# Will this change to a Trainium2 kernel pass its check?

The kernel runs 3 model parts in a row (sdxl, openelm, qwen317) on the 8 cores of one Trainium2 chip. It is written with Tile and Bass and kept as a source tree under src/, which a build step joins into one file. The check builds it, runs it in the instruction-level simulator with the race detector on, and compares the outputs with a reference. The source before the change passes.

## The change

~~~diff
--- a/src/sdxl/cross.py
+++ b/src/sdxl/cross.py
@@ -14,7 +14,7 @@
     for i in range(BLOCKS):
         inst = pe.eng.transpose(view[:, i, :], t["ckH"][:, 128 * i:128 * i + 128], t["ident"][:, :])
     n = pe.did(inst)
-    warm(s, 3, "rows")
+    warm(s, 6, "rows")
     return lambda: act.take(pe, n, t["ckT"][:], view)
 class Groups:
     def __init__(self, s):
@@ -71,45 +71,40 @@
         return lane, lane.take(s.pe, s.pe.did(inst), t["cmT"][:, cols, :], mp[:, 0:n, :])
 def attend(s):
     t, pe, act, dve, g = s.k.t, s.pe, s.act, s.dve, Groups(s)
-    q = g.queries(0, act), g.queries(1, dve)
+    own, theirs = t.pair_of("cross", "next"), t.pair_of("cross", "theirs")
+    q = [g.queries(0, act), g.queries(1, dve)]
+    s.ready(pe, pe.n, t["h2Sa"], t["h2Sb"])
     g.scores(0, q[0])
     g.softmax(0)
     g.scores(1, q[1])
     g.softmax(1)
-    sums, theirs = t.pair_of("cross", "next"), t.pair_of("cross", "theirs")
-    warm(s, 3, "cross")
-    q = [g.queries(2, dve)]
-    normed = [g.normalize(0)]
-    q.append(g.queries(3, dve))
+    q += g.queries(2, dve), g.queries(3, dve)
     s.ready(pe, pe.n, t["s_wcq"])
-    g.scores(2, q[0])
-    put = [g.turn(0, normed[0], act)]
-    g.scores(3, q[1])
-    normed.append(g.normalize(1))
-    g.softmax(2)
-    g.softmax(3)
-    put.append(g.turn(1, normed[1], dve))
-    w = lambda i: t["s_wco"][:, i % BLOCKS, :]
-    mix = lambda i: t["cmT"][:, i, :]
-    mixed = g.mix(0, put[0], dve), g.mix(1, put[1], dve)
-    normed += g.normalize(2), g.normalize(3)
-    for each, part, last in zip(mixed, (range(0, 3), range(3, 5)), (False, True)):
-        pe.wait(*each)
-        project(s, sums, mix, w, part, first=False, last=False)
-        if not last:
-            put.append(g.turn(2, normed[2], act))
-            put.append(g.turn(3, normed[3], dve))
+    for i in (2, 3):
+        g.scores(i, q[i])
+        g.softmax(i)
+    warm(s, 2, "cross")
+    normed = {i: g.normalize(i) for i in (0, 2, 3)}
+    put = {2: g.turn(2, normed[2], act), 3: g.turn(3, normed[3], dve)}
+    normed[1] = g.normalize(1)
     mixed = g.mix(2, put[2], act), g.mix(3, put[3], dve)
+    put |= {0: g.turn(0, normed[0], act), 1: g.turn(1, normed[1], dve)}
+    mix, w = (lambda i: t["cmT"][:, i, :]), (lambda i: t["s_wco"][:, i % BLOCKS, :])
     for each in mixed:
         pe.wait(*each)
     counts = project(s, theirs, mix, w, range(BLOCKS, 2 * BLOCKS))
     for b, lane in enumerate((act, dve)):
         out = t[f"coS{b}"]
         s.ready(lane, lane.take(pe, counts[b], out[:], theirs[:, b, 0:320]), out)
+    for i in range(2):
+        pe.wait(*mixed[i])
+    for each in [g.mix(0, put[0], act), g.mix(1, put[1], dve)]:
+        pe.wait(*each)
+    project(s, own, mix, w, range(BLOCKS), first=False, last=False)
 def run(k):
     with section(k, "cross") as s:
         attend(s)
-        s.finished(s.pe, "h2Sa", "h2Sb", "h2Ra", "h2Rb", "ckT", "cqT", "cP", "cPT", "cmT", "cvH", "s_wco", "ident", *k.pair)
+        s.finished(s.pe, "h2Ra", "h2Rb", "ckT", "cqT", "cP", "cPT", "cmT", "cvH", "s_wco", "ident", *k.pair)
         s.seal(s.act, s.dve)
         s.finished(s.act, "stc", "cP", "cPT", "cmT", "cqT", "epsc", *k.pair)
         s.finished(s.dve, "stc", "cP", "cPT", "cmT", "cqT", *k.pair)
--- a/src/sdxl/plan.py
+++ b/src/sdxl/plan.py
@@ -7,7 +7,7 @@
     "rows": [("sums", (0, 1), ()), ("spread", (2, 3, 4, 5), ()), ("vectors", (7,), ()), ("small", (2,), ("spread",)),
              ("turned", (3, 2), ("spread", "small")), ("keys_turned", (7,), ("vectors",)), ("next", (4, 5), ("spread",)), ("spare", (6,), ())],
     "cross": [("next", (4, 5), ()), ("queries", (6, 7, 6, 7), ()), ("spare", (3,), ()), ("scores", (0, 1, 2, 3), ("spare",)),
-              ("turned", (0, 1, 2, 3), ("scores",)), ("mixed", (6, 7, 6, 7), ("queries",)), ("theirs", (0, 1), ("turned",))],
+              ("turned", (0, 1, 2, 3), ("scores",)), ("mixed", (6, 7, 6, 7), ("queries",)), ("theirs", (2, 3), ("turned",))],
     "ffn": [("spare", (7,), ()), ("ring", tuple(range(8)), ("spare",))],
     "sum": [("sums", (6, 7), ()), ("spare", (4,), ())],
 }
--- a/src/sdxl/rows.py
+++ b/src/sdxl/rows.py
@@ -46,7 +46,7 @@
         n = add_partial(s, sums)
         def ahead():
             add_partial(s, again, last=False)
-            warm(s, 1, "rows")
+            warm(s, 3, "rows")
         norm(s, sums, n, 0, t["c_xn"], (t["h2Sa"], t["h2Sb"]), ahead=ahead, beside=lambda: cross.turn_keys(s, copied))
         s.finished(s.pe, "opR0", "opR1", "sumF", "xr", "turnX", "rows6", "lanes2", "ident", "pair2", "ckH", "c_xn", "stl", "vstage1", *k.pair)
         s.seal(s.act, s.dve)
~~~

## Review

The change reorders the attend function of src/sdxl/cross.py, moves the theirs banks in src/sdxl/plan.py and drops h2Sa and h2Sb from a later finished list. What do the full lines of src/sdxl/cross.py do in queries, scores, softmax, normalize, turn and mix?

~~~text
$ cat -n src/sdxl/cross.py | sed -n '1,80p'
1	from src.common.arena import BF16
2	from src.common.exchange import to_sibling
3	from src.common.fold import project
4	from src.common.order import section
5	from src.common.softmax import divide, exponentials, minus_max
6	from src.common.warm import warm
7	from src.sdxl.config import BLOCKS, ROWS_SENT, SCALE
8	GROUPS = ((0, 0, 3), (0, 3, 2), (1, 0, 3), (1, 3, 2))
9	TILES = [kk for piece in (ROWS_SENT[0] + ROWS_SENT[1], ROWS_SENT[2]) for kk in piece]
10	def turn_keys(s, free):
11	    t, pe, act = s.k.t, s.pe, s.act
12	    pe.wait(s.dve, free)
13	    view = t.bank("rows", "keys_turned").bitcast(BF16).rearrange("p (k n) -> p k n", k=8)[:, 0:BLOCKS, :]
14	    for i in range(BLOCKS):
15	        inst = pe.eng.transpose(view[:, i, :], t["ckH"][:, 128 * i:128 * i + 128], t["ident"][:, :])
16	    n = pe.did(inst)
17	    warm(s, 3, "rows")
18	    return lambda: act.take(pe, n, t["ckT"][:], view)
19	class Groups:
20	    def __init__(self, s):
21	        self.s, st = s, s.k.t["stc"]
22	        self.nmax, self.tot, self.inv = st[:, 0:10], st[:, 10:20], st[:, 20:30]
23	        self.scored, self.exps = {}, {}
24	    def blocks(self, g):
25	        side, first, n = GROUPS[g]
26	        return slice(BLOCKS * side + first, BLOCKS * side + first + n)
27	    def rows(self, side, kk):
28	        c, j = kk // 5, kk % 5
29	        return self.s.k.t[("h2S", "h2R")[side] + "ab"[j // 3]][:, c, j % 3, :]
30	    def queries(self, g, lane):
31	        s, t, (side, first, n) = self.s, self.s.k.t, GROUPS[g]
32	        ps = t.bank("cross", "queries", g).rearrange("p (b n) -> p b n", b=8)
33	        for b in range(n):
34	            for kk in TILES:
35	                col = 128 * (first + b)
36	                inst = s.pe.eng.matmul(ps[:, b, :], t["s_wcq"][:, kk, col:col + 128], self.rows(side, kk), start=kk == TILES[0], stop=kk == TILES[-1])
37	        return lane, lane.take(s.pe, s.pe.did(inst), t["cqT"][:, self.blocks(g), :], ps[:, 0:n, :], SCALE)
38	    def scores(self, g, ready):
39	        s, t, (_, first, n) = self.s, self.s.k.t, GROUPS[g]
40	        s.pe.wait(*ready)
41	        ps, at = t.bank("cross", "scores", g).rearrange("p (b n) -> p b n", b=4), self.blocks(g).start
42	        for b in range(n):
43	            for p in range(2):
44	                rows = slice(64 * p, 64 * p + 64)
45	                inst = s.pe.eng.matmul(ps[rows, b, :], t["cqT"][rows, at + b, :], t["ckT"][rows, first + b, :], start=True, stop=True)
46	        self.scored[g] = ps, s.pe.did(inst)
47	    def softmax(self, g):
48	        t, (_, _, n), cols = self.s.k.t, GROUPS[g], self.blocks(g)
49	        ps, m = self.scored[g]
50	        m = minus_max(self.s, m, ps[:, 0:n, :], self.nmax[:, cols])
51	        self.exps[g] = exponentials(self.s, m, [ps[:, b, :] for b in range(n)], [t["cP"][:, b, :] for b in range(cols.start, cols.stop)],
52	                                    self.nmax[:, cols], self.tot[:, cols])
53	    def normalize(self, g):
54	        t, cols = self.s.k.t, self.blocks(g)
55	        return self.s.dve, divide(self.s, self.exps[g], [t["cP"][:, b, :] for b in range(cols.start, cols.stop)], self.tot[:, cols], self.inv[:, cols])
56	    def turn(self, g, ready, lane):
57	        s, t, n, cols = self.s, self.s.k.t, GROUPS[g][2], self.blocks(g)
58	        s.pe.wait(*ready)
59	        pt = t.bank("cross", "turned", g).bitcast(BF16).rearrange("p (b n) -> p b n", b=8)
60	        for b in range(n):
61	            inst = s.pe.eng.transpose(pt[:, b, :], t["cP"][:, cols.start + b, :], t["ident"][:, :])
62	        return lane, lane.take(s.pe, s.pe.did(inst), t["cPT"][:, cols, :], pt[:, 0:n, :])
63	    def mix(self, g, ready, lane):
64	        s, t, (_, first, n), cols = self.s, self.s.k.t, GROUPS[g], self.blocks(g)
65	        s.pe.wait(*ready)
66	        mp = t.bank("cross", "mixed", g).rearrange("p (b n) -> p b n", b=8)
67	        for b in range(n):
68	            for p in range(2):
69	                col = 128 * (first + b) + 64 * p
70	                inst = s.pe.eng.matmul(mp[64 * p:64 * p + 64, b, :], t["cvH"][:, col:col + 64], t["cPT"][:, cols.start + b, 64 * p:64 * p + 64], start=True, stop=True)
71	        return lane, lane.take(s.pe, s.pe.did(inst), t["cmT"][:, cols, :], mp[:, 0:n, :])
72	def attend(s):
73	    t, pe, act, dve, g = s.k.t, s.pe, s.act, s.dve, Groups(s)
74	    q = g.queries(0, act), g.queries(1, dve)
75	    g.scores(0, q[0])
76	    g.softmax(0)
77	    g.scores(1, q[1])
78	    g.softmax(1)
79	    sums, theirs = t.pair_of("cross", "next"), t.pair_of("cross", "theirs")
80	    warm(s, 3, "cross")
~~~

Those lines showed that turn reads cP and writes cPT through a turned bank, and mix writes the queries-shaped mixed bank. What do the remaining lines of attend and run do with sums, theirs and the finished lists?

~~~text
$ cat -n src/sdxl/cross.py | sed -n '80,130p'
80	    warm(s, 3, "cross")
81	    q = [g.queries(2, dve)]
82	    normed = [g.normalize(0)]
83	    q.append(g.queries(3, dve))
84	    s.ready(pe, pe.n, t["s_wcq"])
85	    g.scores(2, q[0])
86	    put = [g.turn(0, normed[0], act)]
87	    g.scores(3, q[1])
88	    normed.append(g.normalize(1))
89	    g.softmax(2)
90	    g.softmax(3)
91	    put.append(g.turn(1, normed[1], dve))
92	    w = lambda i: t["s_wco"][:, i % BLOCKS, :]
93	    mix = lambda i: t["cmT"][:, i, :]
94	    mixed = g.mix(0, put[0], dve), g.mix(1, put[1], dve)
95	    normed += g.normalize(2), g.normalize(3)
96	    for each, part, last in zip(mixed, (range(0, 3), range(3, 5)), (False, True)):
97	        pe.wait(*each)
98	        project(s, sums, mix, w, part, first=False, last=False)
99	        if not last:
100	            put.append(g.turn(2, normed[2], act))
101	            put.append(g.turn(3, normed[3], dve))
102	    mixed = g.mix(2, put[2], act), g.mix(3, put[3], dve)
103	    for each in mixed:
104	        pe.wait(*each)
105	    counts = project(s, theirs, mix, w, range(BLOCKS, 2 * BLOCKS))
106	    for b, lane in enumerate((act, dve)):
107	        out = t[f"coS{b}"]
108	        s.ready(lane, lane.take(pe, counts[b], out[:], theirs[:, b, 0:320]), out)
109	def run(k):
110	    with section(k, "cross") as s:
111	        attend(s)
112	        s.finished(s.pe, "h2Sa", "h2Sb", "h2Ra", "h2Rb", "ckT", "cqT", "cP", "cPT", "cmT", "cvH", "s_wco", "ident", *k.pair)
113	        s.seal(s.act, s.dve)
114	        s.finished(s.act, "stc", "cP", "cPT", "cmT", "cqT", "epsc", *k.pair)
115	        s.finished(s.dve, "stc", "cP", "cPT", "cmT", "cqT", *k.pair)
116	def exchange_rows(k):
117	    to_sibling(k, [(k.t["h2R" + x], k.t["h2S" + x]) for x in "ab"])
118	def exchange_sums(k):
119	    to_sibling(k, [(k.t[f"coR{b}"], k.t[f"coS{b}"]) for b in range(2)])
~~~

The previous lines gave the group steps of src/sdxl/cross.py but not the order helpers they use. What do ready, finished, seal, take, did and wait do in src/common/order.py, and what do they count?

~~~text
$ cat -n src/common/order.py | sed -n '1,80p'
1	from contextlib import contextmanager
2	from concourse import mybir
3	class Lane:
4	    def __init__(self, name, eng, sem):
5	        self.name, self.eng, self.sem = name, eng, sem
6	        self.start()
7	    def start(self):
8	        self.n, self.seen = 0, {}
9	    def did(self, inst):
10	        inst.then_inc(self.sem, 1)
11	        self.n += 1
12	        return self.n
13	    def wait(self, lane, n=None):
14	        n = lane.n if n is None else n
15	        if self.seen.get(lane.name, 0) < n:
16	            self.eng.wait_ge(lane.sem, n)
17	            self.seen[lane.name] = n
18	    def copy(self, out, src, scale=None):
19	        if self.name == "act":
20	            return self.did(self.eng.copy(out, src) if scale is None else self.eng.activation(out, src, mybir.ActivationFunctionType.Copy, scale=scale))
21	        if scale is None:
22	            return self.did(self.eng.tensor_copy(out, src))
23	        return self.did(self.eng.tensor_scalar(out=out, in0=src, scalar1=scale, scalar2=None, op0=mybir.AluOpType.mult))
24	    def take(self, pe, n, out, src, scale=None):
25	        self.wait(pe, n)
26	        return self.copy(out, src, scale)
27	class Section:
28	    def __init__(self, k, done):
29	        self.k, self.done, self.last, self.sealed = k, done, [], []
30	        self.pe, self.act, self.dve, self.pool = (k.lanes[n] for n in ("pe", "act", "dve", "pool"))
31	        for lane in k.lanes.values():
32	            lane.start()
33	    def ready(self, lane, n, *tensors):
34	        self.done.setdefault((lane.sem, n), []).extend(t[:] for t in tensors)
35	    def finished(self, lane, *tensors):
36	        self.last.append((lane, [self.k.t[t] if isinstance(t, str) else t for t in tensors]))
37	    def early(self, lane, *parts):
38	        for part in parts:
39	            if lane.name == "act":
40	                lane.did(lane.eng.copy(part, self.k.t["epsc"][0:part.shape[0], 0:1]))
41	            else:
42	                lane.did(lane.eng.memset(part, 0.0))
43	        lane.wait(lane)
44	    def touch(self, bank, *tensors):
45	        for t in tensors:
46	            col = self.k.t[t][:, 0, 0:1]
47	            self.pe.eng.matmul(bank[0:1, 0:1], col, col, start=True, stop=True)
48	    def seal(self, *lanes):
49	        self.sealed += lanes
50	    def close(self):
51	        for lane in self.sealed:
52	            mark = self.k.t["seal_" + lane.name]
53	            lane.did(lane.eng.copy(mark[:], self.k.t["epsc"][0:1, 0:1]) if lane.name == "act" else lane.eng.memset(mark[:], 0.0))
54	            self.finished(lane, mark)
55	        for lane, tensors in self.last:
56	            self.ready(lane, lane.n, *tensors)
57	@contextmanager
58	def section(k, name):
59	    done = {}
60	    with k.tc.tile_critical(name=name, done=done):
61	        s = Section(k, done)
62	        yield s
63	        s.close()
~~~

The previous lines did not show where the cross banks lie or when they are free. What do the bank plans and tile lifetimes in src/sdxl/plan.py say of cross, rows and ffn?

~~~text
$ cat -n src/sdxl/plan.py | sed -n '1,80p'
1	from src.common.arena import F32, BF16
2	BANKS = {
3	    "ln1": [("turned", (0, 1, 2), ()), ("vectors", (7,), ()), ("spare", (6,), ())],
4	    "qkv": [("spare", (6,), ()), ("k", (4, 5), ()), ("v", (7, 0), ()), ("q", (1, 2), ()), ("last", (3,), ()), ("mem", (4, 5), ("k",))],
5	    "attn": [("scores", (0, 1), ()), ("turned", (2, 3), ()), ("mixed", (4, 4, 4), ()), ("spare", (7,), ()), ("product", (6,), ()),
6	             ("out0", (5, 7, 6), ("product", "spare")), ("out1", (0, 1, 3, 2), ("scores", "turned")), ("idle", (4,), ("mixed",))],
7	    "rows": [("sums", (0, 1), ()), ("spread", (2, 3, 4, 5), ()), ("vectors", (7,), ()), ("small", (2,), ("spread",)),
8	             ("turned", (3, 2), ("spread", "small")), ("keys_turned", (7,), ("vectors",)), ("next", (4, 5), ("spread",)), ("spare", (6,), ())],
9	    "cross": [("next", (4, 5), ()), ("queries", (6, 7, 6, 7), ()), ("spare", (3,), ()), ("scores", (0, 1, 2, 3), ("spare",)),
10	              ("turned", (0, 1, 2, 3), ("scores",)), ("mixed", (6, 7, 6, 7), ("queries",)), ("theirs", (0, 1), ("turned",))],
11	    "ffn": [("spare", (7,), ()), ("ring", tuple(range(8)), ("spare",))],
12	    "sum": [("sums", (6, 7), ()), ("spare", (4,), ())],
13	}
14	REGIONS = [
15	    ("s_wq", 0, [128, 10, 320], BF16, "setup", "s_self"),
16	    ("s_wk", 6400, [128, 10, 320], BF16, "setup", "s_self"),
17	    ("s_wv", 12800, [128, 10, 320], BF16, "setup", "s_self"),
18	    ("s_wckv", 19200, [128, 2, 16, 160], BF16, "setup", "s_self"),
19	    ("s_wo", 29440, [128, 3, 1280], BF16, "setup", "s_self"),
20	    ("opS0", 47360, [128, 1280], BF16, "s_self", "s_mix"),
21	    *((f"opS1{c}", 49920 + 1280 * i, [128, 640], BF16, "s_self", "s_mix") for i, c in enumerate("ab")),
22	    ("s_wcq", 60160, [128, 10, 640], BF16, "setup", "s_rows"),
23	    ("s_wco", 72960, [128, 5, 1280], BF16, "setup", "s_rows"),
24	    ("s_wg", 0, [128, 10, 640], BF16, "s_mix", "s_ffn"),
25	    ("s_wu", 12800, [128, 10, 640], BF16, "s_mix", "s_ffn"),
26	    ("s_wdn", 111360, [128, 5, 1280], BF16, "s_mix", "s_ffn"),
27	    ("stl", 132352, [128, 20], F32, "s_rows", "s_rows"),
28	    ("resid", 133376, [128, 640], F32, "s_oproj", "end"),
29	    ("rows6", 166912, [2, 6, 640], BF16, "setup", "s_rows"),
30	    ("row_down", 135936, [2, 640], BF16, "setup", "e_in"),
31	    ("norm4", 161792, [128, 4, 640], BF16, "s_rows", "s_rows"),
32	    ("xg", 199680, [128, 640], F32, "s_rows", "s_rows"),
33	    *((f"opR{m}", 37120 + 2560 * m, [128, 1280], BF16, "s_self", "s_oproj") for m in range(2)),
34	    ("ckR", 141312, [128, 8, 160], BF16, "s_self", "s_rows"),
35	    ("cvR", 143872, [128, 8, 160], BF16, "s_self", "s_rows"),
36	    ("h3Ra", 146432, [128, 8, 192], BF16, "s_ag", "s_ffn"),
37	    ("h3Rb", 149504, [128, 8, 192], BF16, "s_ag", "s_ffn"),
38	    ("h3Rc", 152576, [128, 8, 256], BF16, "s_ag", "s_ffn"),
39	    ("rsRa", 156672, [128, 3840], BF16, "s_rs", "e_in"),
40	    ("rsRb", 164352, [128, 1280], BF16, "s_rs", "e_in"),
41	    ("y0R", 166912, [128, 8, 640], BF16, "s_ffn", "end"),
42	    *((f"x{j}", 156672 + 2560 * j, [128, 1280], BF16, "setup", "s_self") for j in range(2)),
43	    *((f"xn{j}", 161792 + 2560 * j, [128, 1280], BF16, "s_self", "s_self") for j in range(2)),
44	    ("st1", 132608, [128, 64], F32, "s_self", "s_self"),
45	    ("st2", 132864, [128, 30], F32, "s_self", "s_self"),
46	    ("hT", 177152, [128, 10, 256], BF16, "s_self", "s_self"),
47	    *((name, a, [128, 2, 256], BF16, "s_self", "s_self") for name, a in (("qT", 187392), ("kTo", 188928), ("kTr", 190464))),
48	    *((name, a, [64, 256], BF16, "s_self", "s_self") for name, a in (("qT2", 188416), ("kTo2", 189952), ("kTr2", 191488))),
49	    ("vo", 192000, [128, 2, 320], BF16, "s_self", "s_self"),
50	    ("vr", 193280, [128, 2, 320], BF16, "s_self", "s_self"),
51	    ("P", 194560, [128, 4, 512], BF16, "s_self", "s_self"),
52	    ("PT", 198656, [128, 3, 4, 256], BF16, "s_self", "s_self"),
53	    ("mixS", 52480, [128, 3, 256], BF16, "setup", "s_self"),
54	    ("xr", 204800, [128, 640], BF16, "setup", "s_oproj"),
55	    ("mem", 111360, [128, 2048], BF16, "setup", "s_self"),
56	    ("memT", 115456, [128, 16, 128], BF16, "s_self", "s_self"),
57	    ("ckvS", 146432, [128, 320], BF16, "s_self", "s_mix"),
58	    ("ckT", 179712, [128, 5, 128], BF16, "s_rows", "s_rows"),
59	    ("c_xn", 182272, [128, 640], BF16, "s_rows", "s_rows"),
60	    *((f"{n}H", 90880 + 1280 * i, [128, 640], BF16, "s_oproj", "s_rows") for i, n in enumerate(("ck", "cv"))),
61	    *((f"h2{x}a", 85760 + 1280 * i, [128, 2, 3, 64], BF16, "s_rows", "s_rows") for i, x in enumerate("SR")),
62	    *((f"h2{x}b", 86528 + 1280 * i, [128, 2, 2, 64], BF16, "s_rows", "s_rows") for i, x in enumerate("SR")),
63	    *((f"co{x}{b}", 88320 + 640 * (2 * i + b), [128, 320], BF16, "s_rows", "s_rows") for i, x in enumerate("SR") for b in range(2)),
64	    ("cqT", 186112, [128, 10, 64], BF16, "s_rows", "s_rows"),
65	    ("cmT", 187392, [128, 10, 64], BF16, "s_rows", "s_rows"),
66	    ("cP", 194560, [128, 10, 128], BF16, "s_rows", "s_rows"),
67	    ("cPT", 197120, [128, 10, 128], BF16, "s_rows", "s_rows"),
68	    ("stc", 132864, [128, 32], F32, "s_rows", "s_rows"),
69	    ("f_xn", 177152, [128, 640], BF16, "s_rows", "s_rows"),
70	    ("h3Sab", 139776, [128, 2, 3, 64], BF16, "s_rows", "s_ag"),
71	    ("h3Sc", 140544, [128, 2, 2, 64], BF16, "s_rows", "s_ag"),
72	    ("hid", 187392, [128, 5, 512], BF16, "s_ffn", "s_ffn"),
73	    ("gel", 192512, [128, 2, 512], BF16, "s_ffn", "s_ffn"),
74	    *((f"rsS{m}", 194560 + 2560 * m, [128, 1280], BF16, "s_ffn", "s_rs") for m in range(3)),
75	    *((f"rsS3{c}", 202240 + 1280 * i, [128, 640], BF16, "s_ffn", "s_rs") for i, c in enumerate("ab")),
76	    ("y0", 204800, [128, 640], BF16, "e_in", "end"),
77	]
~~~

The lines showed h2Sa and h2Sb released only by finished at line 112 before, a release keyed on lane counts, and a cross plan where spare and scores group 3 both name bank 3, turned shares 0 to 3, and theirs moves to 2 and 3. Hazards: warm moved behind scores 3, theirs banks over turned 2 and 3, early h2S release. What does src/common/warm.py do?

~~~text
$ grep -rnE . src/common/warm.py
1:def warm(s, n, stage, use="spare", cut=1):
2:    ident, width = s.k.t["ident"], 4 // cut
3:    moving = ident[:, :].unsqueeze(1).broadcast_to([128, width, 128])
4:    bank = s.k.t.bank(stage, use)[:, 0:128 * width]
5:    for _ in range(n * cut):
6:        s.pe.eng.matmul(bank, ident[:, :], moving, start=True, stop=True)
~~~

src/common/warm.py lines 1 to 6, called with cut=1 as the cross warm is, write 512 columns of t.bank(stage, spare) with start=True and no wait; plan.py puts the cross spare at bank 3, where scores group 3 lies. Which lines of src/common define bank and pair_of?

~~~text
$ grep -rnE 'def (bank|pair_of|banks|__getitem__|check)|BANKS' src/common
src/common/arena.py:19:    def banks(self, stage, use):
src/common/arena.py:21:    def bank(self, stage, use, i=0):
src/common/arena.py:23:    def pair_of(self, stage, use, i=0):
src/common/arena.py:42:    def __getitem__(self, name):
~~~

The reading of the scores banks is the other side of the moved warm. Which engines read ps in minus_max and exponentials, and what do they make pe wait for?

~~~text
$ cat -n src/common/softmax.py | sed -n '1,60p'
1	from src.common.kernel import Act, Alu, AX
2	def minus_max(s, n, ps, out):
3	    s.dve.wait(s.pe, n)
4	    return s.dve.did(s.dve.eng.tensor_reduce(out=out, in_=ps, axis=AX.X, op=Alu.max, negate=True))
5	def exponentials(s, n, ps, P, nmax, tot):
6	    s.act.wait(s.dve, n)
7	    for b, (src, out) in enumerate(zip(ps, P)):
8	        n = s.act.did(s.act.eng.activation(out, src, Act.Exp, bias=nmax[:, b:b + 1], accum_out=tot[:, b:b + 1]))
9	    return n
10	def divide(s, n, P, tot, inv):
11	    dve = s.dve
12	    dve.wait(s.act, n)
13	    dve.wait(dve, dve.did(dve.eng.reciprocal(inv, tot)))
14	    for b, out in enumerate(P):
15	        n = dve.did(dve.eng.tensor_scalar(out=out, in0=out, scalar1=inv[:, b:b + 1], scalar2=None, op0=Alu.mult))
16	    return n
~~~

In src/common/softmax.py dve reduces and act exponentiates ps, and no line there makes pe wait. Two hazards stand: warm on bank 3, and the own projection now last before finished. Does bank map index 3 to bank 3?

~~~text
$ cat -n src/common/arena.py | sed -n '1,80p'
1	from concourse import mybir
2	F32, BF16 = mybir.dt.float32, mybir.dt.bfloat16
3	SLAB = 212480
4	SIZE = {F32: 4, BF16: 2}
5	class Arena:
6	    def __init__(self, nc, steps):
7	        self.nc, self.steps, self.regions, self.at, self.uses = nc, steps, [], {}, {}
8	        slab = nc.alloc_sbuf_tensor("arena", [128, SLAB // 4], F32)
9	        self.base = nc.lookup_mloc(slab).addr
10	        self.pair = [nc.alloc_psum_tensor(f"pair{i}", [128, 2, 512], F32) for i in range(4)]
11	    def plan_banks(self, table):
12	        for stage, uses in table.items():
13	            holder = {}
14	            for use, banks, leaving in uses:
15	                for q in banks:
16	                    assert holder.get(q, use) in (use, *leaving), f"{stage}: {use} takes bank {q} of {holder[q]}"
17	                    holder[q] = use
18	            self.uses[stage] = {use: banks for use, banks, _ in uses}
19	    def banks(self, stage, use):
20	        return [self.pair[q // 2][:, q % 2, :] for q in self.uses[stage][use]]
21	    def bank(self, stage, use, i=0):
22	        return self.banks(stage, use)[i]
23	    def pair_of(self, stage, use, i=0):
24	        a, b = self.uses[stage][use][2 * i:2 * i + 2]
25	        assert a % 2 == 0 and b == a + 1
26	        return self.pair[a // 2]
27	    def place(self, name, offset, shape, dtype, first, last):
28	        size = SIZE[dtype]
29	        for n in shape[1:]:
30	            size *= n
31	        a, b = self.steps.index(first), self.steps.index(last)
32	        assert a <= b and name not in self.at, f"{name}: {first} comes after {last}, or a name used twice"
33	        assert offset % 32 == 0 and offset + size <= SLAB, f"{name}: [{offset}, {offset + size}) does not fit"
34	        for other, lo, hi, c, d in self.regions:
35	            clash = offset < hi and lo < offset + size and a <= d and c <= b
36	            assert not clash, f"{name} and {other} share bytes while both are live"
37	        self.regions.append((name, offset, offset + size, a, b))
38	        self.at[name] = self.nc.alloc_sbuf_tensor_at(name, list(shape), dtype, offset=self.base + offset)
39	    def place_all(self, table):
40	        for row in table:
41	            self.place(*row)
42	    def __getitem__(self, name):
43	        return self.at[name]
~~~

The earlier lines did not show how project counts its matmuls. Does project in src/common/fold.py increment pe's semaphore when last is False?

~~~text
$ grep -rnE . src/common/fold.py
1:from src.common.arena import BF16
2:from src.common.kernel import Act, Alu
3:from src.common.warm import warm
4:def halves(ap):
5:    return ap.rearrange("p (a n) -> p a n", a=2)
6:def start_from(s, pair, resid, ident, bias):
7:    for b in range(2):
8:        s.pe.eng.matmul(pair[:, b, 0:320], ident[:, :], resid[:, 320 * b:320 * b + 320], start=True, stop=False)
9:    add_row(s, pair, bias)
10:def add_row(s, pair, row, alone=False):
11:    for b in range(2):
12:        inst = s.pe.eng.matmul(pair[:, b, 0:320], s.k.t["lanes2"][:, :], row[:, 320 * b:320 * b + 320], start=alone, stop=alone)
13:    return s.pe.did(inst)
14:def project(s, pair, lhs, w, steps, first=True, last=True):
15:    pe, counts = s.pe, []
16:    for b in range(2):
17:        for i in steps:
18:            for c in range(2):
19:                col = 640 * c + 320 * b
20:                inst = pe.eng.matmul(pair[64 * c:64 * c + 64, b, 0:320], lhs(i), w(i)[:, col:col + 320],
21:                                     start=first and i == steps[0], stop=last and i == steps[-1])
22:        if last:
23:            counts.append(pe.did(inst))
24:    return counts
25:PIECES = ((0, 3), (3, 5))
26:def layer_norm(s, pair, n, gain, bias, xg, xn, st, small, stage, eps, ahead=None, beside=None):
27:    k, pe, act, dve = s.k, s.pe, s.act, s.dve
28:    bn, mom, tot = st[:, 0:12].rearrange("p (a b) -> p a b", b=6), st[:, 12:14], st[:, 14:18]
29:    ahead() if ahead else warm(s, 5, stage)
30:    for b in range(2):
31:        dve.wait(pe, n[b])
32:        m = dve.did(dve.eng.bn_stats(out=bn[:, b, :], in_=pair[:, b, 0:320]))
33:    dve.wait(dve, m)
34:    dve.wait(dve, dve.did(dve.eng.bn_aggr(out=mom, in_=bn)))
35:    m = dve.did(dve.eng.scalar_tensor_tensor(out=mom[:, 1:2], in0=mom[:, 0:1], scalar=mom[:, 0:1], in1=mom[:, 1:2], op0=Alu.mult, op1=Alu.add))
36:    pe.wait(dve, m)
37:    m = pe.did(pe.eng.matmul(small[:, 0:2], k.t["pair2"][:, :], mom, start=True, stop=True))
38:    put = beside() if beside else warm(s, 6, stage)
39:    dve.wait(pe, m)
40:    dve.wait(dve, dve.did(dve.eng.tensor_copy(tot[:, 0:2], small[:, 0:2])))
(60 lines in all)
~~~

src/common/arena.py lines 19 to 26 make both spare and scores index 3 pair 1's second bank, and fold.py lines 14 to 24 count a projection only when last is True. The own projection is thus uncounted after mix 1. The race detector's scope is needed for the warm and scores overlap in bank 3, and the docs may give it in words. Which lines of the docs name the race detector?

~~~text
$ grep -rnE 'race detector|races? on PSUM|data race' docs
(library or docs, not printed)
~~~

The PSUM page, docs/trainium-docs/memories/02-psum.md line 206, answers the detector question: unordered use of one bank and quadrant by two engines is reported. How the changed kernel runs depends on the warm hazard in bank 3 and the uncounted own projection.

## Verdict

1. The change reorders attend, moves theirs to banks 2 and 3, releases h2Sa and h2Sb early and moves the cross warm behind scores and softmax of group 3.
2. Before, warm (old line 80) preceded scores(3) on pe, so plan.py lines 9 and 10 let spare and scores index 3 share bank 3. arena.py lines 19 to 22 resolve both to pair[1][:, 1, :].
3. Now pe issues scores(3), then warm(s, 2, "cross"). warm.py lines 1 to 6 write bank 3 with start=True and no wait. softmax.py lines 2 to 9 read that bank on dve and act, and no line there makes pe wait; the first pe wait on that group's results is in turn, behind warm. The overwrite is unordered, and the PSUM page says that the detector raises on it. plan_banks checks the table alone, so the build likely accepts it.
4. The own projection now ends the section with last=False, and fold.py lines 22 and 23 count nothing for it. finished uses the pe count of mix 1, so s_wco, cmT and pair[2] are released too early; who that hits stays open.
5. Theirs in banks 2 and 3 follows pe waits on put[2] and put[3] inside mix, so it is ordered.
6. h2S is read on pe by groups 0 and 1, counted before its release: closed on pe.
7. Step 3 weighs most: data race.

Forecast: data race.

## The check

~~~text
tile_stack_sdxl_openelm_qwen317.py: 41 modules, 1823 lines
E   concourse.bass_interp.WorkerRaceCondition: Worker process crashed during simulation: 1 (exit code 1), 2 (exit code 1), 5 (exit code 1), 6 (exit code 1), 7 (exit code 1), 8 (exit code 1)
E   Worker 1 raised bass_rust.PsumBankConflict: PSUM bank conflict (core 0): DVE READ(pair1) and the earlier PE WRITE(pair1) both use PSUM bank 3, partitions 0-31, and nothing orders them: the earlier instruction is PE instruction #514 and engine DVE is only synchronized with PE instructions through #512. Two engines may not access one 2048-byte PSUM bank within the same 32-partition quadrant at the same time, reads included and whether or not their bytes overlap (here partitions 0-127 on PE and 0-127 on DVE): the bank is one single-ported RAM per partition and the hardware does not arbitrate. On trn2 the NEFF runs to completion and NRT reports TRAINIUM_NC_ERROR_TYPE_PSUM_COLLISION (NRT_EXEC_COMPLETED_WITH_ERR, code 1004), a colliding read can return corrupted data and a colliding Activation or DVE write is mostly dropped; measured for every pairing of a PE write, an Activation read or write and a DVE read or write in one block, clean across quadrants and across banks. Order the two with a semaphore wait, or put them on different banks. (neuron-cc's scheduler fences such pairs, in a 
E   Prior Instruction I-4579 :  PE Matmult out=[dt.float32@pair1_set+512:[[1024, 128], [1, 512]]] in=[dt.bfloat16@timed_kernel/ident_94_set:[[128, 128], [0, 4], [1, 128]], dt.bfloat16@timed_kernel/ident_94_set:[[128, 128], [1, 128]]] start_tensor_calc=True stop_tensor_calc=True tile_size=(128, 128) tile_position=(0, 0)  layer=timed_kernel
E   Current Instruction I-4574 : DVE TensorReduce wait:S[lane_pe]>=71 out=[dt.float32@timed_kernel/stc_178_set+8:[[32, 128], [1, 2]]] in=[dt.float32@pair1_set+512:[[1024, 128], [128, 2], [1, 128]]] op=AluOpType.max axis=AxisListType.X negate=True  update:S[lane_dve]++1 layer=timed_kernel
E   Prior WRITE AP: PhysicalAccessPattern(ap=[[1024, 128], [1, 512]], offset=512, dtype=dt.float32, dynamic_ap_info=None, memref='pair1', memsetref='pair1_set', shape_register=None, bass_ap=None)
E   Current READ AP: PhysicalAccessPattern(ap=[[1024, 128], [128, 2], [1, 128]], offset=512, dtype=dt.float32, dynamic_ap_info=None, memref='pair1', memsetref='pair1_set', shape_register=None, bass_ap=None)
E   Prior Instruction Traceback:
E     File "test_sim_stack_sdxl_openelm_qwen317.py", line 1161, in test_tile_stack_sdxl_openelm_qwen317
E       _rtest()
E     File "test_sim_stack_sdxl_openelm_qwen317.py", line 867, in test_tile_stack_sdxl_openelm_qwen317
E       _ret = tile_stack_sdxl_openelm_qwen317_kernel(tc, ins, outs)
E     File "src/main.py:14, in tile_stack_sdxl_openelm_qwen317_kernel
E       schedule__run(common_kernel__Kernel(tc, ins, outs, schedule__STEPS))
E     File "src/schedule.py:39, in schedule__run
E       sdxl_cross__run(k)
E     File "src/sdxl/cross.py:106, in sdxl_cross__run
E       sdxl_cross__attend(s)
E     File "src/sdxl/cross.py:86, in sdxl_cross__attend
E       common_warm__warm(s, 2, "cross")
E     File "src/common/warm.py:6, in common_warm__warm
E       s.pe.eng.matmul(bank, ident[:, :], moving, start=True, stop=True)
E   Current Instruction Traceback:
E     File "test_sim_stack_sdxl_openelm_qwen317.py", line 1161, in test_tile_stack_sdxl_openelm_qwen317
E       _rtest()
E     File "test_sim_stack_sdxl_openelm_qwen317.py", line 867, in test_tile_stack_sdxl_openelm_qwen317
E       _ret = tile_stack_sdxl_openelm_qwen317_kernel(tc, ins, outs)
E     File "src/main.py:14, in tile_stack_sdxl_openelm_qwen317_kernel
E       schedule__run(common_kernel__Kernel(tc, ins, outs, schedule__STEPS))
E     File "src/schedule.py:39, in schedule__run
E       sdxl_cross__run(k)
E     File "src/sdxl/cross.py:106, in sdxl_cross__run
E       sdxl_cross__attend(s)
E     File "src/sdxl/cross.py:85, in sdxl_cross__attend
E       g.softmax(i)
E     File "src/sdxl/cross.py:50, in softmax
E       m = common_softmax__minus_max(self.s, m, ps[:, 0:n, :], self.nmax[:, cols])
E     File "src/common/softmax.py:4, in common_softmax__minus_max
E       return s.dve.did(s.dve.eng.tensor_reduce(out=out, in_=ps, axis=common_kernel__AX.X, op=common_kernel__Alu.max, negate=True))
E   (The other workers' errors are in this exception's `raised`, and on stderr.)
1 failed
~~~

## Finding the cause

The run answered: PE's warm of src/sdxl/cross.py overwrote PSUM bank 3 while DVE's group 3 maximum was unordered against it. A cure can give spare a bank whose readers pe has already waited for. Which lines of src call warm or name the cross spare, so that a moved bank changes no other use?

~~~text
$ grep -rnE 'warm\(|"spare"' src
src/sdxl/cross.py:17:    warm(s, 6, "rows")
src/sdxl/cross.py:86:    warm(s, 2, "cross")
src/sdxl/attn.py:92:        warm(s, 8, "attn", cut=4)
src/sdxl/attn.py:97:                warm(s, 1 + u % 2, "attn")
src/sdxl/attn.py:107:        warm(s, 3, "attn", "idle", cut=2)
src/sdxl/attn.py:117:        warm(s, 4, "attn", "idle", cut=2)
src/sdxl/rows.py:18:            warm(s, 4, "rows", cut=2)
src/sdxl/rows.py:24:    warm(s, 2, "rows", cut=2)
src/sdxl/rows.py:49:            warm(s, 3, "rows")
src/sdxl/rows.py:59:        warm(s, 6, "rows")
src/sdxl/rows.py:64:        warm(s, 6, "rows")
src/sdxl/plan.py:3:    "ln1": [("turned", (0, 1, 2), ()), ("vectors", (7,), ()), ("spare", (6,), ())],
src/sdxl/plan.py:4:    "qkv": [("spare", (6,), ()), ("k", (4, 5), ()), ("v", (7, 0), ()), ("q", (1, 2), ()), ("last", (3,), ()), ("mem", (4, 5), ("k",))],
src/sdxl/plan.py:5:    "attn": [("scores", (0, 1), ()), ("turned", (2, 3), ()), ("mixed", (4, 4, 4), ()), ("spare", (7,), ()), ("product", (6,), ()),
src/sdxl/plan.py:6:             ("out0", (5, 7, 6), ("product", "spare")), ("out1", (0, 1, 3, 2), ("scores", "turned")), ("idle", (4,), ("mixed",))],
src/sdxl/plan.py:8:             ("turned", (3, 2), ("spread", "small")), ("keys_turned", (7,), ("vectors",)), ("next", (4, 5), ("spread",)), ("spare", (6,), ())],
src/sdxl/plan.py:9:    "cross": [("next", (4, 5), ()), ("queries", (6, 7, 6, 7), ()), ("spare", (3,), ()), ("scores", (0, 1, 2, 3), ("spare",)),
src/sdxl/plan.py:11:    "ffn": [("spare", (7,), ()), ("ring", tuple(range(8)), ("spare",))],
src/sdxl/plan.py:12:    "sum": [("sums", (6, 7), ()), ("spare", (4,), ())],
src/sdxl/ffn.py:49:        warm(s, 12, "ffn")
src/sdxl/ffn.py:75:    warm(s, 1, "sum")
src/sdxl/ffn.py:79:    warm(s, 1, "sum")
src/sdxl/qkv.py:12:        warm(s, 2, "qkv")
src/sdxl/ln1.py:42:    warm(s, 13, "ln1", cut=2)
src/qwen317/plan.py:3:    "q_intake": [("picked", (2,), ()), ("small", (3,), ()), ("turned", (4,), ()), ("spare", (5,), ())],
src/qwen317/plan.py:4:    "q_ffn": [("gated", (0, 1, 2, 3), ()), ("turned", (4, 5), ()), ("spare", (7,), ()), ("down", (6, 7, 0, 1), ("gated", "spare"))],
src/qwen317/plan.py:5:    "q_sum": [("sums", (2, 3), ()), ("spare", (4,), ())],
src/qwen317/ffn.py:46:    s.touch(t.bank("q_ffn", "spare"), "q_wdn0")
src/qwen317/ffn.py:71:        warm(s, 12, "q_ffn")
src/qwen317/ffn.py:72:        s.touch(t.bank("q_ffn", "spare"), "q_wg", "q_wu")
src/qwen317/ffn.py:90:        warm(s, 8, "q_sum")
src/common/quarter.py:12:    idle = (lambda n: warm(s, n, stage)) if stage else lambda n: None
src/common/warm.py:1:def warm(s, n, stage, use="spare", cut=1):
src/common/fold.py:29:    ahead() if ahead else warm(s, 5, stage)
src/common/fold.py:38:    put = beside() if beside else warm(s, 6, stage)
src/openelm/attn.py:22:    warm(s, 3, "e_attn")
src/openelm/attn.py:35:        warm(s, 1, "e_attn")
src/openelm/attn.py:46:    warm(s, 1, "e_attn")
src/openelm/attn.py:57:        warm(s, 10, "e_attn")
src/openelm/hand_over.py:23:        warm(s, 10, "e_intake")
(46 lines in all)
~~~

The early release of h2Sa and h2Sb lets the gate and up stream start sooner. Which lines of src/sdxl/loads.py name gate, up or down?

~~~text
$ grep -rnE 'gate|up|down' src/sdxl/loads.py
16:    for n in ("gate", "up"):
20:    for i, load in enumerate(in_columns(t["s_wdn"], t["s_wdn"][:], tiles(ins["sdxl_w_down"]))):
21:        out[f"down{i}"] = [load]
~~~

plan.py lines 18 and 25 put s_wckv and s_wu on shared bytes. Which lines of src release s_wckv, s_wg or s_wu, and on which lane?

~~~text
$ grep -rnE 's_wckv|s_wg|s_wu|"s_wq"|"s_wk"|"s_wv"' src/sdxl
src/sdxl/cross_kv.py:21:            inst = s.pe.eng.matmul(self.ps.rearrange("p (a n) -> p a n", a=2), t["memT"][:, kk, :], t["s_wckv"][:, :, kk, :], start=kk == 0, stop=kk == KT_MEM - 1)
src/sdxl/attn.py:118:        s.finished(s.pe, "qT", "kTo", "kTr", "qT2", "kTo2", "kTr2", "vo", "vr", "P", "PT", "ident", "mixS", "s_wo", "memT", "s_wckv")
src/sdxl/plan.py:15:    ("s_wq", 0, [128, 10, 320], BF16, "setup", "s_self"),
src/sdxl/plan.py:16:    ("s_wk", 6400, [128, 10, 320], BF16, "setup", "s_self"),
src/sdxl/plan.py:17:    ("s_wv", 12800, [128, 10, 320], BF16, "setup", "s_self"),
src/sdxl/plan.py:18:    ("s_wckv", 19200, [128, 2, 16, 160], BF16, "setup", "s_self"),
src/sdxl/plan.py:24:    ("s_wg", 0, [128, 10, 640], BF16, "s_mix", "s_ffn"),
src/sdxl/plan.py:25:    ("s_wu", 12800, [128, 10, 640], BF16, "s_mix", "s_ffn"),
src/sdxl/ffn.py:30:            product(gates, t["s_wg"], i, steps)
src/sdxl/ffn.py:32:                product(ups, t["s_wu"], i, steps)
src/sdxl/ffn.py:37:        product(gates, t["s_wg"], i, ROWS_SENT[-1])
src/sdxl/ffn.py:39:            product(ups, t["s_wu"], i, ROWS_SENT[-1])
src/sdxl/ffn.py:42:        product(ups, t["s_wu"], i)
src/sdxl/ffn.py:56:        s.finished(s.pe, "ident", "h3Ra", "h3Rb", "h3Rc", "s_wg", "s_wu", "s_wdn", "hid")
src/sdxl/loads.py:9:    out["ckv"] += [(t["s_wckv"], t["s_wckv"][:, i].rearrange("p (g j) n -> p g j n", j=RUN), runs(ins[n], KT_MEM // RUN, RUN))
src/sdxl/qkv.py:19:            project("k", i, 128, HALF, lambda kk: t["s_wk"][:, kk, cols], hT, (act, dve)[i % 2], t["kTo"][:, i, :])
src/sdxl/qkv.py:24:            project("v", j, 128, 64 * HEADS, lambda kk: t["hT"][:, kk, 128 * j:128 * j + 128], lambda kk: t["s_wv"][:, kk, :],
src/sdxl/qkv.py:30:            project("q", i, 128, HALF, lambda kk: t["s_wq"][:, kk, cols], hT, (dve, act)[i % 2], t["qT"][:, i, :], SCALE)
src/sdxl/qkv.py:38:            for a, w in ((0, "s_wk"), (64, "s_wq")):
src/sdxl/qkv.py:48:        s.finished(s.pe, "s_wq", "s_wk", "s_wv", "hT", "xn0", "xn1", "ident", "vstage0", "mem")
~~~

An edit of the attend function needs the changed file's own lines. What is the exact order of queries, scores, softmax and warm in the changed attend?

~~~text
$ cat -n src/sdxl/cross.py | sed -n '72,112p'
72	def attend(s):
73	    t, pe, act, dve, g = s.k.t, s.pe, s.act, s.dve, Groups(s)
74	    own, theirs = t.pair_of("cross", "next"), t.pair_of("cross", "theirs")
75	    q = [g.queries(0, act), g.queries(1, dve)]
76	    s.ready(pe, pe.n, t["h2Sa"], t["h2Sb"])
77	    g.scores(0, q[0])
78	    g.softmax(0)
79	    g.scores(1, q[1])
80	    g.softmax(1)
81	    q += g.queries(2, dve), g.queries(3, dve)
82	    s.ready(pe, pe.n, t["s_wcq"])
83	    for i in (2, 3):
84	        g.scores(i, q[i])
85	        g.softmax(i)
86	    warm(s, 2, "cross")
87	    normed = {i: g.normalize(i) for i in (0, 2, 3)}
88	    put = {2: g.turn(2, normed[2], act), 3: g.turn(3, normed[3], dve)}
89	    normed[1] = g.normalize(1)
90	    mixed = g.mix(2, put[2], act), g.mix(3, put[3], dve)
91	    put |= {0: g.turn(0, normed[0], act), 1: g.turn(1, normed[1], dve)}
92	    mix, w = (lambda i: t["cmT"][:, i, :]), (lambda i: t["s_wco"][:, i % BLOCKS, :])
93	    for each in mixed:
94	        pe.wait(*each)
95	    counts = project(s, theirs, mix, w, range(BLOCKS, 2 * BLOCKS))
96	    for b, lane in enumerate((act, dve)):
97	        out = t[f"coS{b}"]
98	        s.ready(lane, lane.take(pe, counts[b], out[:], theirs[:, b, 0:320]), out)
99	    for i in range(2):
100	        pe.wait(*mixed[i])
101	    for each in [g.mix(0, put[0], act), g.mix(1, put[1], dve)]:
102	        pe.wait(*each)
103	    project(s, own, mix, w, range(BLOCKS), first=False, last=False)
104	def run(k):
105	    with section(k, "cross") as s:
106	        attend(s)
107	        s.finished(s.pe, "h2Ra", "h2Rb", "ckT", "cqT", "cP", "cPT", "cmT", "cvH", "s_wco", "ident", *k.pair)
108	        s.seal(s.act, s.dve)
109	        s.finished(s.act, "stc", "cP", "cPT", "cmT", "cqT", "epsc", *k.pair)
110	        s.finished(s.dve, "stc", "cP", "cPT", "cmT", "cqT", *k.pair)
111	def exchange_rows(k):
112	    to_sibling(k, [(k.t["h2R" + x], k.t["h2S" + x]) for x in "ab"])
~~~

The lines answered: src/sdxl/cross.py line 86 is the one cross warm, queries 0 to 3 all stand before it, and scores 2 and 3 make pe wait for the copies out of banks 6 and 7. The loads lines did not show where gate and up land in full. Does the kernel pass with the spare bank at 6?

The message names DVE's TensorReduce on PSUM bank 3 and PE's Matmult that wrote the same bank with nothing between them. In src/sdxl/cross.py, the loop at lines 83 to 85 puts the scores of group 3 into bank 3 and softmax(3) lets dve take the maximum from it. Line 86, which the change moved behind that loop, makes warm.py lines 5 and 6 fill spare, also bank 3 in plan.py line 9. No pe wait lies between. Before the change the warm preceded scores(3). Bank 6 is free at line 86: cross.py line 40 makes pe wait for the group 2 copy before scores(2), and mix(2) writes bank 6 later on the same engine.

~~~diff
--- a/src/sdxl/plan.py
+++ b/src/sdxl/plan.py
@@ -6,8 +6,8 @@
              ("out0", (5, 7, 6), ("product", "spare")), ("out1", (0, 1, 3, 2), ("scores", "turned")), ("idle", (4,), ("mixed",))],
     "rows": [("sums", (0, 1), ()), ("spread", (2, 3, 4, 5), ()), ("vectors", (7,), ()), ("small", (2,), ("spread",)),
              ("turned", (3, 2), ("spread", "small")), ("keys_turned", (7,), ("vectors",)), ("next", (4, 5), ("spread",)), ("spare", (6,), ())],
-    "cross": [("next", (4, 5), ()), ("queries", (6, 7, 6, 7), ()), ("spare", (3,), ()), ("scores", (0, 1, 2, 3), ("spare",)),
-              ("turned", (0, 1, 2, 3), ("scores",)), ("mixed", (6, 7, 6, 7), ("queries",)), ("theirs", (2, 3), ("turned",))],
+    "cross": [("next", (4, 5), ()), ("queries", (6, 7, 6, 7), ()), ("scores", (0, 1, 2, 3), ()), ("spare", (6,), ("queries",)),
+              ("turned", (0, 1, 2, 3), ("scores",)), ("mixed", (6, 7, 6, 7), ("queries", "spare")), ("theirs", (2, 3), ("turned",))],
     "ffn": [("spare", (7,), ()), ("ring", tuple(range(8)), ("spare",))],
     "sum": [("sums", (6, 7), ()), ("spare", (4,), ())],
 }
~~~

The kernel likely passes. The warm matmuls then touch bank 6, whose last reader pe has waited for, and bank 3 keeps the scores of group 3 until dve and act have read them. The uncounted own projection remains the open risk, though later pe counts likely cover it.

~~~text
tile_stack_sdxl_openelm_qwen317.py: 41 modules, 1823 lines
Relative error of output 0 in the simulator: 4.930e-03
Relative error of output 1 in the simulator: 6.267e-03
Relative error of output 2 in the simulator: 7.393e-03
1 passed
~~~

## Why

In the changed src/sdxl/cross.py, warm(s, 2, "cross") at line 86 follows scores(3) and softmax(3). In src/sdxl/plan.py the cross spare and group 3's scores were both bank 3, so the warm matmuls on pe wrote the bank from which minus_max in src/common/softmax.py takes the maximum on dve. No pe wait for that read stood before the warm. The run reported PsumBankConflict on bank 3: PE's write was instruction #514, while DVE was synchronized only through #512. A patch to the cross row of plan.py alone, which put spare in bank 6, made the check pass.

In these runs, the cross warm held while its bank had yet to receive group 3's scores (the source before) or after pe had waited for the copy out of its bank (the version that passed), and failed with dve's read of its bank still unordered against it.

Read before the verdict: src/sdxl/cross.py:1-80, src/sdxl/cross.py:80-130, src/common/order.py:1-80, src/sdxl/plan.py:1-80, src/common/softmax.py:1-60, src/common/arena.py:1-80.
